# Will this change to a Trainium2 kernel pass its check?

The kernel runs 3 model parts in a row (whispe, codegen350, persimmon) on the 8 cores of one Trainium2 chip. It is written with Tile and Bass and kept as a source tree under src/, which a build step joins into one file. The check builds it, runs it in the instruction-level simulator with the race detector on, and compares the outputs with a reference. The source before the change passes.

## The change

~~~diff
--- a/src/codegen350/plan.py
+++ b/src/codegen350/plan.py
@@ -7,8 +7,8 @@
     | {f"y1{j}": Place(A + 40 * KB + 2 * KB * j, (32, 1024), BF, "hand3", "end") for j in (0, 1)}
 )
 _SMALL = {
-    "a2_nm": Place(A + 44 * KB, (128, 4, 2), BF, "attn2", "attn2"),
-    "a2_rc": Place(A + 44 * KB + 32, (128, 4, 2), F32, "attn2", "attn2"),
+    "a2_nm": Place(A + 48 * KB, (128, 4, 2), BF, "attn2", "attn2"),
+    "a2_rc": Place(A + 48 * KB + 32, (128, 4, 2), F32, "attn2", "attn2"),
     "lm_st": Place(A + 44 * KB + 128, (32, 12), F32, "hand3", "hand3"),
     "lm_mv": Place(A + 44 * KB + 192, (32, 2), F32, "hand3", "hand3"),
     "lm_ve": Place(A + 44 * KB + 224, (32, 8), F32, "hand3", "hand3"),
--- a/src/common/consts.py
+++ b/src/common/consts.py
@@ -2,7 +2,7 @@
 from src.common.types import ALU, AX
 NEG = -(2.0 ** 100)
 LOADED = (16 * 5, 16 * 10, 16 * 5)
-BANK = (6, 4, 0)
+BANK = (6, 0, 2)
 SEMS = ("c_pool", "c_ld0", "c_ld1", "c_ld2", "c_cols", "c_vec", "c_sel")
 IDENT, FILLED, SHAPED = 2, 12, 19
 def _row(k, queue, dst, name, sem):
@@ -18,6 +18,8 @@
     _vectors(k, k.sp, 1)
     for dst, name in (("bo", "whispe_b_o"), ("bd1", "whispe_b_down"), ("bd2", "codegen350_b_down"), ("bd3", "persimmon_b_down")):
         _row(k, k.sp, k.t[dst][:], name, "c_ld1")
+def sp_third(k):
+    k.sp.wait_ge(k.s["a1_av"], 6)
     _vectors(k, k.sp, 2)
 def sp_angles(k):
     for name in ("cos", "sin"):
--- a/src/common/plan.py
+++ b/src/common/plan.py
@@ -1,4 +1,4 @@
-from src.common.arena import CONST, END, RING, B, Place
+from src.common.arena import CONST, END, RING, A, B, Place
 from src.common.types import BF, F32, KB
 _C = CONST
 PLACES = {
@@ -13,8 +13,8 @@
     "spread": Place(_C + 1952, (128, 2, 2, 16, 2), BF),
     "vb": Place(_C + 2208, (128, 8), BF),
     "vrow0": Place(B + 19 * KB, (1, 18 * 128), BF, "start", "norm1"),
-    "vrow1": Place(B + 32 * KB, (1, 40 * 128), BF, "start", "out1"),
-    "vrow2": Place(RING, (1, 40 * 128), BF, "start", "out1"),
+    "vrow1": Place(RING, (1, 40 * 128), BF, "start", "out1"),
+    "vrow2": Place(A + 38 * KB, (1, 40 * 128), BF, "out1", "hand2"),
     "vf": Place(_C + 2432, (128, 104), F32),
     "bv": Place(_C + 2880, (1, 128), BF),
     "hello": Place(_C + 3456, (128, 8, 16), BF),
--- a/src/schedule/first.py
+++ b/src/schedule/first.py
@@ -25,7 +25,10 @@
         stream.issue(k, loads, n)
     consts.sp_angles(k)
     o1.sp_own_rows(k)
-    for n in range(5, 15):
+    for n in range(5, 8):
+        stream.issue(k, loads, n)
+    consts.sp_third(k)
+    for n in range(8, 15):
         stream.issue(k, loads, n)
 def pool(k):
     consts.pool_ident(k)
@@ -34,15 +37,13 @@
     for m in range(6):
         n1.pool_rstd(k, m)
     consts.pool_shape(k)
-    for g in (0, 1):
-        o1.pool_deal(k, g)
-    for g in (0, 1):
-        own.pool_rstd(k, o1.NORM[g])
-        if g:
-            k.pool.wait_ge(k.s["r_e20b"], 16)
-            own.pool_gather(k, o1.NORM[1], "e21", "hall11")
-        else:
-            own.pool_gather_halves(k, o1.NORM[0], "e20", "hall10")
+    o1.pool_deal(k, 0)
+    own.pool_rstd(k, o1.NORM[0])
+    own.pool_gather_halves(k, o1.NORM[0], "e20", "hall10")
+    o1.pool_deal(k, 1)
+    own.pool_rstd(k, o1.NORM[1])
+    k.pool.wait_ge(k.s["r_e20b"], 16)
+    own.pool_gather(k, o1.NORM[1], "e21", "hall11")
     for q in range(4):
         mlp.pool_part(k, q, f"e3{q}", f"land1{q}")
     own.pool_rstd(k, HAND2)
@@ -71,20 +72,21 @@
     n1.lift(k, 5)
     consts.dve_sel(k)
     q1.dve_values(k, 1)
-    consts.dve_columns(k, 1)
-    a1.dve(k)
+    a1.dve_blocks(k)
     u0, u1 = o1.NORM
     own.dve_stats(k, u0)
     own.dve_moments(k, u0)
+    a1.dve_norm(k, 4)
     own.dve_scale(k, u0)
+    a1.dve_norm(k, 5)
     own.dve_lift(k, u0)
     o1.dve_low(k, 0)
+    consts.dve_columns(k, 1)
     own.dve_stats(k, u1)
     own.dve_moments(k, u1)
     own.dve_scale(k, u1)
     own.dve_lift(k, u1)
     o1.dve_low(k, 1)
-    consts.dve_columns(k, 2)
     for g in (0, 1):
         mlp.dve_gain(k, m1.FFN[g])
     for q in range(4):
@@ -95,6 +97,7 @@
     own.dve_stats(k, HAND2)
     own.dve_moments(k, HAND2)
     own.dve_scale(k, HAND2)
+    consts.dve_columns(k, 2)
     own.dve_lift(k, HAND2)
     for q in (4, 5):
         mlp.dve_part(k, q, m1.BANKS[q][1])
@@ -117,11 +120,13 @@
     q1.act_evacuate(k, 0)
     n1.lift(k, 4)
     q1.act_evacuate(k, 1)
-    a1.act(k)
+    a1.act_blocks(k)
     u0, u1 = o1.NORM
     own.act_keep(k, u0)
+    a1.act_lift(k, 4)
     own.act_scale(k, u0)
     own.act_lift(k, u0)
+    a1.act_lift(k, 5)
     own.act_keep(k, u1)
     own.act_scale(k, u1)
     own.act_lift(k, u1)
@@ -163,25 +168,23 @@
     n1.pe_turn(k, 5)
     q1.pe(k, 1)
     q1.pe_values(k, 1)
-    k.pe.wait_ge(k.s["q1_vv"], 1)
+    k.pe.wait_ge(k.s["q1_ev"], 8)
+    k.pe.wait_ge(k.s["q1_pad"], 5)
+    a1.pe_blocks(k)
+    a1.pe_logits(k)
+    k.pe.wait_ge(k.s["a1_mx"], 24)
+    o1.pe(k, 0)
+    a1.pe_mix(k, 4)
+    a1.pe_turn(k, 4)
+    a1.pe_mix(k, 5)
+    own.pe_turn(k, o1.NORM[0])
+    a1.pe_turn(k, 5)
+    k.pe.wait_ge(k.s["ln_lo"], 2)
     consts.pe_columns(k, 1)
-    a1.pe(k)
-    k.pe.wait_ge(k.s["a1_mx"], 24)
-    o1.pe_open(k, 0)
-    a1.pe_last(k, 4)
-    o1.pe_open(k, 1)
-    a1.pe_last(k, 5)
-    for i in (0, 1):
-        o1.pe_half(k, 0, i)
-    o1.pe_half(k, 1, 0)
-    own.pe_turn(k, o1.NORM[0])
-    o1.pe_half(k, 1, 1)
-    k.pe.wait_ge(k.s["ln_lo"], 2)
-    consts.pe_columns(k, 2)
+    o1.pe(k, 1)
     k.pe.wait_ge(k.s["a1_mn"], 6)
     k.pe.wait_ge(k.s["a1_lf"], 6)
     own.pe_turn(k, o1.NORM[1])
-    warm.pe(k, 8, 3)
     big, small = m1.FFN
     k.pe.wait_ge(k.s["ln_lo"], 4)
     k.pe.wait_ge(k.s["ln_ea"], 2)
@@ -192,7 +195,6 @@
             mlp.pe_up(k, big, tile, half)
     k.pe.wait_ge(k.s["w4"], 16)
     k.pe.wait_ge(k.s["ge"], 4)
-    k.pe.wait_ge(k.s["c_vec"], 4)
     for q in range(4):
         if q >= 2:
             k.pe.wait_ge(k.s["da"], q - 1)
@@ -209,6 +211,7 @@
     f1.pe_sum(k, 0)
     for tile in (2, 3):
         mlp.pe_up(k, small, tile)
+    consts.pe_columns(k, 2)
     k.pe.wait_ge(k.s["da"], 4)
     k.pe.wait_ge(k.s["db"], 4)
     own.pe_turn(k, HAND2)
--- a/src/whispe/attention.py
+++ b/src/whispe/attention.py
@@ -2,50 +2,59 @@
 from src.common import warm
 from src.whispe.config import Attn as C
 SEMS = sm.sems(C)
-def pe(k):
-    k.pe.wait_ge(k.s["q1_ev"], 8)
-    k.pe.wait_ge(k.s["q1_vv"], 2)
-    k.pe.wait_ge(k.s["q1_pad"], 5)
+def pe_blocks(k):
     sm.pe_scores(k, C, 0)
-    warm.pe(k, 8, 5)
+    warm.pe(k, 3, 5)
     sm.pe_scores(k, C, 1)
-    warm.pe(k, 5, 5)
-    k.pe.wait_ge(k.s["c_vec"], 3)
-    for b in (0, 1, 2):
+    warm.pe(k, 3, 5)
+    for b in (0, 1):
+        sm.pe_scores(k, C, 2 * b + 2)
         sm.pe_rows(k, C, b)
-        if b < 2:
-            sm.pe_scores(k, C, 2 * b + 2)
         for a in range(6):
             sm.pe_logits(k, C, b, a)
             if b and a == 1:
-                sm.pe_mix(k, C, 2 * b - 2)
-            if b < 2 and a == 2:
+                sm.pe_mix(k, C, 0)
+            if a == 2:
                 sm.pe_scores(k, C, 2 * b + 3)
             if b and a == 3:
-                sm.pe_turn(k, C, 2 * b - 2)
-                sm.pe_mix(k, C, 2 * b - 1)
-        if b:
-            sm.pe_turn(k, C, 2 * b - 1)
-def pe_last(k, n):
+                sm.pe_turn(k, C, 0)
+                sm.pe_mix(k, C, 1)
+    sm.pe_turn(k, C, 1)
+    for n in (2, 3):
+        sm.pe_mix(k, C, n)
+        if n == 2:
+            sm.pe_rows(k, C, 2)
+        sm.pe_turn(k, C, n)
+def pe_logits(k):
+    for a in range(6):
+        sm.pe_logits(k, C, 2, a)
+def pe_mix(k, n):
     sm.pe_mix(k, C, n)
+def pe_turn(k, n):
     sm.pe_turn(k, C, n)
-def dve(k):
+def dve_blocks(k):
     for n in (0, 1, 2, 3):
         sm.dve_max(k, C, n)
     for n in (0, 1):
         sm.dve_max(k, C, n + 4)
         sm.dve_norm(k, C, n)
-    for n in (2, 3, 4, 5):
+    for n in (2, 3):
         sm.dve_norm(k, C, n)
-def act(k):
-    for b in (0, 1, 2):
+def dve_norm(k, n):
+    sm.dve_norm(k, C, n)
+def act_blocks(k):
+    for b in (0, 1):
         sm.act_rows(k, C, b)
         for a in range(6):
             sm.act_exp(k, C, b, a)
             if b and a == 3:
-                sm.act_lift(k, C, 2 * b - 2)
-        if b:
-            sm.act_lift(k, C, 2 * b - 1)
-    for n in (4, 5):
-        sm.act_lift(k, C, n)
+                sm.act_lift(k, C, 0)
+    sm.act_lift(k, C, 1)
+    sm.act_lift(k, C, 2)
+    sm.act_rows(k, C, 2)
+    sm.act_lift(k, C, 3)
+    for a in range(6):
+        sm.act_exp(k, C, 2, a)
+def act_lift(k, n):
+    sm.act_lift(k, C, n)
 
~~~

## Review

The diff moves BANK in src/common/consts.py from (6, 4, 0) to (6, 0, 2), splits off sp_third, and moves the calls of dve_columns and pe_columns. What do the loads, pe_columns and dve_columns in that file wait on and increment, and which PSUM bank does each touch?

~~~text
$ cat -n src/common/consts.py | sed -n '1,80p'
1	from src.common.plan import STEP, VECTORS
2	from src.common.types import ALU, AX
3	NEG = -(2.0 ** 100)
4	LOADED = (16 * 5, 16 * 10, 16 * 5)
5	BANK = (6, 4, 0)
6	SEMS = ("c_pool", "c_ld0", "c_ld1", "c_ld2", "c_cols", "c_vec", "c_sel")
7	IDENT, FILLED, SHAPED = 2, 12, 19
8	def _row(k, queue, dst, name, sem):
9	    queue.dma_start(dst, k.ins[name].rearrange("(o n) -> o n", o=1)).then_inc(k.s[sem], 16)
10	def _vectors(k, queue, step):
11	    for name, parts, cols, first in VECTORS[step]:
12	        at = first - STEP[step]
13	        _row(k, queue, k.t[f"vrow{step}"][:, 128 * at:128 * (at + parts * cols)], name, f"c_ld{step}")
14	def act_early(k):
15	    _vectors(k, k.act, 0)
16	    _row(k, k.act, k.t["bv"][:], "whispe_b_v", "c_ld0")
17	def sp_late(k):
18	    _vectors(k, k.sp, 1)
19	    for dst, name in (("bo", "whispe_b_o"), ("bd1", "whispe_b_down"), ("bd2", "codegen350_b_down"), ("bd3", "persimmon_b_down")):
20	        _row(k, k.sp, k.t[dst][:], name, "c_ld1")
21	    _vectors(k, k.sp, 2)
22	def sp_angles(k):
23	    for name in ("cos", "sin"):
24	        k.sp.dma_start(k.t[name][:], k.ins["codegen350_" + name].rearrange("(p m) d -> p m d", p=128)).then_inc(k.s["c_ld2"], 16)
25	def pe_columns(k, step):
26	    k.pe.wait_ge(k.s[f"c_ld{step}"], LOADED[step])
27	    for name, parts, cols, first in VECTORS[step]:
28	        for x in range(parts * cols):
29	            h, j, at = x // cols, x % cols, first - STEP[step]
30	            row = k.t[f"vrow{step}"][:, 128 * (at + h * cols):128 * (at + h * cols + cols)]
31	            mm = k.pe.matmul(k.bank[BANK[step]][:, at + x:at + x + 1], row[:, j::cols], k.t["ones"][0:1, 0:1], start=True, stop=True)
32	    mm.then_inc(k.s["c_cols"], 1)
33	def dve_columns(k, step):
34	    bank = k.bank[BANK[step]]
35	    k.dve.wait_ge(k.s["c_cols"], step + 1)
36	    k.dve.tensor_copy(k.t["vf"][:, STEP[step]:STEP[step + 1]], bank[:, 0:STEP[step + 1] - STEP[step]]).then_inc(k.s["c_vec"], 1)
37	    if step == 0:
38	        k.dve.tensor_copy(k.t["vb"][:], bank[:, 8:16]).then_inc(k.s["c_vec"], 1)
39	def pool_ident(k):
40	    s = k.s["c_pool"]
41	    k.pool.memset(k.t["ident"][:], 1.0).then_inc(s, 1)
42	    k.pool.wait_ge(s, 1)
43	    k.pool.affine_select(k.t["ident"][:], k.t["ident"][:], [[-1, 128]], ALU.is_equal, 0.0, base=0, channel_multiplier=1).then_inc(s, 1)
44	def pool_fill(k):
45	    t, s = k.t, k.s["c_pool"]
46	    for name, value in (("half", -0.5), ("ones", 1.0), ("sel", 0.0), ("seltmp", 1.0), ("mask", 0.0), ("maskT", 0.0), ("spread", 1.0)):
47	        k.pool.memset(t[name][:], value).then_inc(s, 1)
48	    k.pool.memset(t["swap"][:, :, 0], -1.0).then_inc(s, 1)
49	    k.pool.memset(t["swap"][:, :, 1], 1.0).then_inc(s, 1)
50	    k.pool.memset(t["cosT"][:], 1.0).then_inc(s, 1)
51	def pool_shape(k):
52	    t, s = k.t, k.s["c_pool"]
53	    k.pool.wait_ge(s, FILLED)
54	    k.pool.affine_select(t["seltmp"][:], t["seltmp"][:], [[1, 16], [16, 8]], ALU.is_equal, 0.0, base=0, channel_multiplier=-1).then_inc(s, 1)
55	    for name, sign in (("mask", 1), ("maskT", -1)):
56	        k.pool.affine_select(t[name][:], t[name][:], [[-sign, 128]], ALU.is_ge, NEG, base=0, channel_multiplier=sign).then_inc(s, 1)
57	    for e in (0, 1):
58	        k.pool.affine_select(t["swap"][:, :, e], t["swap"][:, :, e], [[-2, 64]], ALU.is_equal, 0.0, base=e - 1, channel_multiplier=1).then_inc(s, 1)
59	    k.pool.affine_select(t["spread"][:, :, 0], t["spread"][:, :, 0], [[0, 2], [-1, 16], [0, 2]], ALU.is_equal, 0.0, base=0, channel_multiplier=1).then_inc(s, 1)
60	    k.pool.affine_select(t["spread"][:, :, 1], t["spread"][:, :, 1], [[0, 2], [0, 16], [0, 2]], ALU.is_equal, 0.0, base=-16, channel_multiplier=1).then_inc(s, 1)
61	def dve_sel(k):
62	    k.dve.wait_ge(k.s["c_pool"], FILLED + 1)
63	    with k.nc.allow_low_precision("sums of one 1 and zeros"):
64	        k.dve.tensor_reduce(k.t["sel"][:, 80:96], k.t["seltmp"][:], AX.X, ALU.add).then_inc(k.s["c_sel"], 1)
~~~

pe_columns waits c_ld{step}, writes columns of BANK[step] and raises c_cols (lines 26-32); dve_columns waits c_cols and raises c_vec (35-38). Readers of vf and waits on c_vec were not in those lines. The diff drops the waits c_vec 3 and c_vec 4: which lines read vf or wait c_vec, c_cols, c_ld2, and which touch vrow2?

~~~text
$ grep -rnE 'c_vec|"vf"|c_cols|c_ld[12]|vrow|"bd[123]"|"bo"|a1_av"|q1_vv|ln_lo"|dve_gain|def (sp|pool|pe|dve|act)_deal' src
src/bringup/l1.py:49:    bo = row(k, "whispe_b_o", 1024, "bo")
src/common/mlp.py:17:def dve_gain(k, f):
src/common/mlp.py:18:    hall, vf = k.t[f.hall], k.t["vf"]
src/common/mlp.py:19:    k.dve.wait_ge(k.s["c_vec"], 3)
src/common/mlp.py:37:    k.act.wait_ge(k.s["c_vec"], 3)
src/common/mlp.py:43:    k.act.activation(dst, src, ACT.Gelu_apprx_tanh, bias=k.t["vf"][:, f.b_up + tile:f.b_up + tile + 1]).then_inc(k.s["ge"], 1)
src/common/consts.py:6:SEMS = ("c_pool", "c_ld0", "c_ld1", "c_ld2", "c_cols", "c_vec", "c_sel")
src/common/consts.py:13:        _row(k, queue, k.t[f"vrow{step}"][:, 128 * at:128 * (at + parts * cols)], name, f"c_ld{step}")
src/common/consts.py:19:    for dst, name in (("bo", "whispe_b_o"), ("bd1", "whispe_b_down"), ("bd2", "codegen350_b_down"), ("bd3", "persimmon_b_down")):
src/common/consts.py:20:        _row(k, k.sp, k.t[dst][:], name, "c_ld1")
src/common/consts.py:24:        k.sp.dma_start(k.t[name][:], k.ins["codegen350_" + name].rearrange("(p m) d -> p m d", p=128)).then_inc(k.s["c_ld2"], 16)
src/common/consts.py:30:            row = k.t[f"vrow{step}"][:, 128 * (at + h * cols):128 * (at + h * cols + cols)]
src/common/consts.py:32:    mm.then_inc(k.s["c_cols"], 1)
src/common/consts.py:35:    k.dve.wait_ge(k.s["c_cols"], step + 1)
src/common/consts.py:36:    k.dve.tensor_copy(k.t["vf"][:, STEP[step]:STEP[step + 1]], bank[:, 0:STEP[step + 1] - STEP[step]]).then_inc(k.s["c_vec"], 1)
src/common/consts.py:38:        k.dve.tensor_copy(k.t["vb"][:], bank[:, 8:16]).then_inc(k.s["c_vec"], 1)
src/common/plan.py:15:    "vrow0": Place(B + 19 * KB, (1, 18 * 128), BF, "start", "norm1"),
src/common/plan.py:16:    "vrow1": Place(B + 32 * KB, (1, 40 * 128), BF, "start", "out1"),
src/common/plan.py:17:    "vrow2": Place(RING, (1, 40 * 128), BF, "start", "out1"),
src/common/plan.py:18:    "vf": Place(_C + 2432, (128, 104), F32),
src/common/plan.py:23:    "bo": Place(_C + 4 * KB, (1, 1024), BF),
src/common/plan.py:24:    "bd1": Place(END - 4 * KB, (1, 1024), BF),
src/common/plan.py:25:    "bd2": Place(END - 2 * KB, (1, 1024), BF),
src/common/plan.py:26:    "bd3": Place(_C + 6 * KB, (1, 2048), BF),
src/common/ownnorm.py:4:SEMS = ("ln_x", "ln_st", "ln_ag", "ln_ve", "ln_pw", "ln_hi", "ln_nb", "ln_na", "ln_nc", "ln_tp", "ln_ea", "ln_eb", "ln_lo")
src/whispe/fold.py:7:    k.dve.wait_ge(k.s["c_vec"], 2)
src/whispe/fold.py:9:        k.dve.tensor_scalar_mul(k.t["wf1"][:, :, c], k.t["wqkv1"][:, :, c], k.t["vf"][:, g + c:g + c + 1]).then_inc(k.s["q1_wf"], 1)
src/whispe/fold.py:13:    k.pe.wait_ge(k.s["c_vec"], 2)
src/whispe/fold.py:22:    vf, bank = k.t["vf"], k.bank[7]
src/whispe/fold.py:24:    k.act.wait_ge(k.s["c_vec"], 2)
src/whispe/outproj.py:13:def pool_deal(k, g):
src/whispe/outproj.py:24:        k.pe.matmul(out, k.t["ones"][0:1, 0:OWN[g]], k.t["bo"][:, cols], start=True, stop=False)
src/whispe/outproj.py:45:        k.dve.tensor_tensor(k.t["x1l"][r, cols], k.bank[4 * g + i][r, :], k.t["x1h"][r, cols], ALU.subtract).then_inc(k.s["ln_lo"], 1)
src/whispe/finish.py:9:        k.pe.matmul(out, k.t["ones"][0:1, 0:OWN[g]], k.t["bd1"][:, cols], start=True, stop=False)
src/whispe/attention.py:7:    k.pe.wait_ge(k.s["q1_vv"], 2)
src/whispe/attention.py:13:    k.pe.wait_ge(k.s["c_vec"], 3)
src/whispe/qkv.py:3:SEMS = ("q1_mm", "q1_ev", "q1_vv", "q1_pad")
src/whispe/qkv.py:45:    k.dve.tensor_copy(k.t["v1"][:, a:b, :, 0:64], src).then_inc(k.s["q1_vv"], 1)
src/persimmon/up.py:7:def dve_gain(k):
src/persimmon/up.py:8:    vf, g, b = k.t["vf"], COL["persimmon_g_m"], COL["persimmon_b_m"]
(52 lines in all)
~~~

dve_gain and the gelu lift in src/common/mlp.py wait c_vec 3 themselves (lines 19, 37); dve_low reads bank 4*g+i and raises ln_lo (outproj.py:45). The schedule's order decides who stands ahead of the moved columns. What is the order on sp and pool in src/schedule/first.py around the hunks?

~~~text
$ cat -n src/schedule/first.py | sed -n '1,80p'
1	from src.codegen350 import attention as a2
2	from src.codegen350 import finish as f2
3	from src.codegen350 import mlp as m2
4	from src.codegen350 import qkv as q2
5	from src.codegen350 import tables as tb
6	from src.common import consts, exchange, mlp, stream, warm
7	from src.common import ownnorm as own
8	from src.common import softmax as sm
9	from src.schedule.common import HAND2, end
10	from src.whispe import attention as a1
11	from src.whispe import finish as f1
12	from src.whispe import fold
13	from src.whispe import mlp as m1
14	from src.whispe import norm_in as n1
15	from src.whispe import outproj as o1
16	from src.whispe import qkv as q1
17	def sp(k, loads):
18	    for m in (0, 1, 2, 3):
19	        n1.sp_tokens(k, m)
20	    stream.issue(k, loads, 0)
21	    for m in (4, 5):
22	        n1.sp_tokens(k, m)
23	    consts.sp_late(k)
24	    for n in (1, 2, 3, 4):
25	        stream.issue(k, loads, n)
26	    consts.sp_angles(k)
27	    o1.sp_own_rows(k)
28	    for n in range(5, 15):
29	        stream.issue(k, loads, n)
30	def pool(k):
31	    consts.pool_ident(k)
32	    consts.pool_fill(k)
33	    exchange.hello(k)
34	    for m in range(6):
35	        n1.pool_rstd(k, m)
36	    consts.pool_shape(k)
37	    for g in (0, 1):
38	        o1.pool_deal(k, g)
39	    for g in (0, 1):
40	        own.pool_rstd(k, o1.NORM[g])
41	        if g:
42	            k.pool.wait_ge(k.s["r_e20b"], 16)
43	            own.pool_gather(k, o1.NORM[1], "e21", "hall11")
44	        else:
45	            own.pool_gather_halves(k, o1.NORM[0], "e20", "hall10")
46	    for q in range(4):
47	        mlp.pool_part(k, q, f"e3{q}", f"land1{q}")
48	    own.pool_rstd(k, HAND2)
49	    own.pool_gather_halves(k, HAND2, "e4", "hall2")
50	    k.pool.wait_ge(k.s["r_e4b"], 16)
51	    for q in (4, 5):
52	        mlp.pool_part(k, q, f"e3{q}", f"land1{q}")
53	    f1.pool_collect(k, 0)
54	    for q in (6, 7):
55	        mlp.pool_part(k, q, f"e5{m2.PIECES[q][0]}", f"land2{m2.PIECES[q][0]}")
56	def dve(k):
57	    q1.dve_pads(k)
58	    n1.dve_moments(k, 0)
59	    n1.dve_moments(k, 1)
60	    n1.dve_scale(k, 0)
61	    n1.dve_moments(k, 2)
62	    consts.dve_columns(k, 0)
63	    n1.dve_moments(k, 3)
64	    n1.lift(k, 1)
65	    fold.dve(k)
66	    n1.lift(k, 3)
67	    n1.dve_moments(k, 4)
68	    n1.dve_moments(k, 5)
69	    n1.dve_scale(k, 5)
70	    q1.dve_values(k, 0)
71	    n1.lift(k, 5)
72	    consts.dve_sel(k)
73	    q1.dve_values(k, 1)
74	    consts.dve_columns(k, 1)
75	    a1.dve(k)
76	    u0, u1 = o1.NORM
77	    own.dve_stats(k, u0)
78	    own.dve_moments(k, u0)
79	    own.dve_scale(k, u0)
80	    own.dve_lift(k, u0)
~~~

The first half of src/schedule/first.py holds the sp and pool order. The PE and ACT hunks of the diff lie further down in the same file. What follows HAND2 on DVE and ACT there?

~~~text
$ cat -n src/schedule/first.py | sed -n '81,160p'
81	    o1.dve_low(k, 0)
82	    own.dve_stats(k, u1)
83	    own.dve_moments(k, u1)
84	    own.dve_scale(k, u1)
85	    own.dve_lift(k, u1)
86	    o1.dve_low(k, 1)
87	    consts.dve_columns(k, 2)
88	    for g in (0, 1):
89	        mlp.dve_gain(k, m1.FFN[g])
90	    for q in range(4):
91	        mlp.dve_part(k, q, m1.BANKS[q][1])
92	        if q == 2:
93	            tb.dve_tables(k)
94	    q2.dve_pads(k)
95	    own.dve_stats(k, HAND2)
96	    own.dve_moments(k, HAND2)
97	    own.dve_scale(k, HAND2)
98	    own.dve_lift(k, HAND2)
99	    for q in (4, 5):
100	        mlp.dve_part(k, q, m1.BANKS[q][1])
101	    mlp.dve_gain(k, m2.FFN)
102	    for n in (0, 1):
103	        q2.dve_products(k, n)
104	    q2.dve_values(k)
105	    a2.dve(k)
106	    for q in (6, 7):
107	        mlp.dve_part(k, q, m2.PIECES[q][1][1])
108	def act(k):
109	    consts.act_early(k)
110	    n1.act_scale(k, 1)
111	    n1.lift(k, 0)
112	    n1.act_scale(k, 2)
113	    n1.act_scale(k, 3)
114	    n1.lift(k, 2)
115	    fold.act(k)
116	    n1.act_scale(k, 4)
117	    q1.act_evacuate(k, 0)
118	    n1.lift(k, 4)
119	    q1.act_evacuate(k, 1)
120	    a1.act(k)
121	    u0, u1 = o1.NORM
122	    own.act_keep(k, u0)
123	    own.act_scale(k, u0)
124	    own.act_lift(k, u0)
125	    own.act_keep(k, u1)
126	    own.act_scale(k, u1)
127	    own.act_lift(k, u1)
128	    for tile in range(4):
129	        mlp.act_gelu(k, m1.FFN[0], tile)
130	    for q in range(4):
131	        mlp.act_part(k, q, m1.BANKS[q][0])
132	        if q < 2:
133	            tb.act_turned(k, q)
134	    for tile in (0, 1):
135	        mlp.act_gelu(k, m1.FFN[1], tile)
136	    own.act_keep(k, HAND2)
137	    own.act_scale(k, HAND2)
138	    own.act_lift(k, HAND2)
139	    for tile in (2, 3):
140	        mlp.act_gelu(k, m1.FFN[1], tile)
141	    for q in (4, 5):
142	        mlp.act_part(k, q, m1.BANKS[q][0])
143	    q2.act_values(k)
144	    for n in (0, 1):
145	        q2.act_turned(k, n)
146	    a2.act(k)
147	    for tile in range(4):
148	        mlp.act_gelu(k, m2.FFN, tile)
149	        sm.act_lift(k, a2.C, tile)
150	    for q in (6, 7):
151	        mlp.act_part(k, q, m2.PIECES[q][1][0])
152	def pe(k):
153	    k.pe.wait_ge(k.s["c_pool"], 12)
154	    n1.pe_turn(k, 0)
155	    consts.pe_columns(k, 0)
156	    for m in (1, 2, 3):
157	        n1.pe_turn(k, m)
158	    fold.pe(k)
159	    warm.pe(k, 2, 2)
160	    q1.pe(k, 0)
~~~

The sp, DVE and ACT orders are printed, and BANKS of the parts not. The earlier list of c_vec and ln_lo lines stopped at 40 of 52, so files under src/schedule were not shown; HAND2 comes from src/schedule/common.py. Which lines there name HAND2, and how are the loads released?

~~~text
$ grep -rnE . src/schedule/common.py
1:from src.codegen350 import attention as a2
2:from src.codegen350 import finish as f2
3:from src.codegen350 import mlp as m2
4:from src.codegen350 import qkv as q2
5:from src.codegen350 import tables as tb
6:from src.common import consts, mlp, ownnorm
7:from src.common.sems import PARTS, RING
8:from src.persimmon import down as d3
9:from src.persimmon import finish as f3
10:from src.persimmon import up as u3
11:from src.whispe import attention as a1
12:from src.whispe import finish as f1
13:from src.whispe import fold
14:from src.whispe import mlp as m1
15:from src.whispe import norm_in as n1
16:from src.whispe import outproj as o1
17:from src.whispe import qkv as q1
18:LOCAL = RING + PARTS + ("sent", "end1", "end2", "end3") + consts.SEMS + ownnorm.SEMS + mlp.SEMS
19:LOCAL += n1.SEMS + fold.SEMS + q1.SEMS + a1.SEMS + o1.SEMS + f1.SEMS + tb.SEMS + q2.SEMS + a2.SEMS + f2.SEMS + u3.SEMS + f3.SEMS
20:REMOTE = ("r_hello",) + o1.REMOTE + m1.REMOTE + f1.REMOTE + q2.REMOTE + m2.REMOTE + f2.REMOTE + u3.REMOTE + d3.REMOTE + f3.REMOTE
21:HAND2 = ownnorm.Own(2, (0, 64), (6, 7), (2, 3), "y0", "own2", "ln")
22:def end(k, name):
23:    for engine in (k.pe, k.act, k.dve, k.pool):
24:        engine.drain().then_inc(k.s[name], 1)
~~~

src/schedule/common.py shows no release of the loads, but line 21 gives HAND2 banks (6, 7) and (2, 3), while the diff puts the step 2 columns in bank 2 between pe_up and own.pe_turn(HAND2). Which of those banks do pe_turn and dve_lift of src/common/ownnorm.py write and read, and with what waits?

~~~text
$ cat -n src/common/ownnorm.py | sed -n '1,80p'
1	from typing import NamedTuple
2	from src.common.exchange import gather
3	from src.common.types import ACT, ALU, BF, EPS
4	SEMS = ("ln_x", "ln_st", "ln_ag", "ln_ve", "ln_pw", "ln_hi", "ln_nb", "ln_na", "ln_nc", "ln_tp", "ln_ea", "ln_eb", "ln_lo")
5	class Own(NamedTuple):
6	    u: int
7	    rows: tuple
8	    x: tuple
9	    turned: tuple
10	    keep: str
11	    own: str
12	    scratch: str
13	    @property
14	    def r(self):
15	        return slice(*self.rows)
16	def dve_stats(k, o):
17	    st = k.t[o.scratch + "_st"]
18	    k.dve.wait_ge(k.s["ln_x"], 2 * o.u + 1)
19	    k.dve.bn_stats(st[o.r, 0:6], k.bank[o.x[0]][o.r, :])
20	    k.dve.wait_ge(k.s["ln_x"], 2 * o.u + 2)
21	    k.dve.bn_stats(st[o.r, 6:12], k.bank[o.x[1]][o.r, :]).then_inc(k.s["ln_st"], 1)
22	def dve_moments(k, o):
23	    mv, ve = k.t[o.scratch + "_mv"], k.t[o.scratch + "_ve"]
24	    k.dve.wait_ge(k.s["ln_st"], o.u + 1)
25	    k.dve.bn_aggr(mv[o.r], k.t[o.scratch + "_st"][o.r]).then_inc(k.s["ln_ag"], 1)
26	    k.dve.wait_ge(k.s["ln_ag"], o.u + 1)
27	    k.dve.tensor_scalar_add(ve[o.r, 0:1], mv[o.r, 1:2], EPS).then_inc(k.s["ln_ve"], 1)
28	def pool_rstd(k, o):
29	    k.pool.wait_ge(k.s["ln_ve"], o.u + 1)
30	    rs, ve = k.t[o.scratch + "_rs"], k.t[o.scratch + "_ve"]
31	    k.pool.tensor_tensor(rs[o.r, 0:1], ve[o.r, 0:1], k.t["half"][o.r, 0:1], ALU.pow).then_inc(k.s["ln_pw"], 1)
32	def act_keep(k, o):
33	    k.act.wait_ge(k.s["ln_st"], o.u + 1)
34	    for i in (0, 1):
35	        k.act.copy(k.t[o.keep][o.r, 512 * i:512 * i + 512], k.bank[o.x[i]][o.r, :]).then_inc(k.s["ln_hi"], 1)
36	def dve_scale(k, o):
37	    mv, rs, nb = (k.t[o.scratch + x] for x in ("_mv", "_rs", "_nb"))
38	    k.dve.wait_ge(k.s["ln_pw"], o.u + 1)
39	    k.dve.tensor_scalar(nb[o.r, 0:1], mv[o.r, 0:1], rs[o.r, 0:1], -1.0, ALU.mult, ALU.mult).then_inc(k.s["ln_nb"], 1)
40	    k.dve.wait_ge(k.s["ln_hi"], 2 * o.u + 1)
41	    k.dve.tensor_scalar(k.t[o.scratch + "_n"][o.r, 0:512], k.bank[o.x[0]][o.r, :], mv[o.r, 0:1], rs[o.r, 0:1], ALU.subtract, ALU.mult).then_inc(k.s["ln_na"], 1)
42	def act_scale(k, o):
43	    if o.u:
44	        k.act.wait_ge(k.s["ln_tp"], 2 * o.u)
45	    k.act.wait_ge(k.s["ln_nb"], o.u + 1)
46	    rs, nb = k.t[o.scratch + "_rs"], k.t[o.scratch + "_nb"]
47	    k.act.activation(k.t[o.scratch + "_n"][o.r, 512:1024], k.bank[o.x[1]][o.r, :], ACT.Identity, bias=nb[o.r, 0:1], scale=rs[o.r, 0:1]).then_inc(k.s["ln_nc"], 1)
48	def pe_turn(k, o):
49	    k.pe.wait_ge(k.s["ln_na"], o.u + 1)
50	    k.pe.wait_ge(k.s["ln_nc"], o.u + 1)
51	    n, ng = k.t[o.scratch + "_n"], o.rows[1] - o.rows[0]
52	    for c in range(8):
53	        out = k.bank[o.turned[c // 4]][:].bitcast(BF)[:, ng * (c % 4):ng * (c % 4) + ng]
54	        tp = k.pe.transpose(out, n[o.r, c::8], k.t["ident"][o.r, o.r])
55	        if c % 4 == 3:
56	            tp.then_inc(k.s["ln_tp"], 1)
57	def act_lift(k, o):
58	    ng = o.rows[1] - o.rows[0]
59	    k.act.wait_ge(k.s["ln_tp"], 2 * o.u + 1)
60	    src = k.bank[o.turned[0]][:].bitcast(BF)[:, 0:4 * ng].rearrange("p (c t) -> p c t", c=4)
61	    k.act.copy(k.t[o.own][:, 0:4], src).then_inc(k.s["ln_ea"], 1)
62	def dve_lift(k, o):
63	    ng = o.rows[1] - o.rows[0]
64	    k.dve.wait_ge(k.s["ln_tp"], 2 * o.u + 2)
65	    src = k.bank[o.turned[1]][:].bitcast(BF)[:, 0:4 * ng].rearrange("p (c t) -> p c t", c=4)
66	    k.dve.tensor_copy(k.t[o.own][:, 4:8], src).then_inc(k.s["ln_eb"], 1)
67	def pool_gather(k, o, name, hall):
68	    k.pool.wait_ge(k.s["ln_ea"], o.u + 1)
69	    k.pool.wait_ge(k.s["ln_eb"], o.u + 1)
70	    gather(k, name, k.t[hall][:].rearrange("p r c t -> p r (c t)"), k.t[o.own][:].rearrange("p c t -> p (c t)"))
71	def pool_gather_halves(k, o, name, hall):
72	    n = 4 * (o.rows[1] - o.rows[0])
73	    dst, src = k.t[hall][:].rearrange("p r c t -> p r (c t)"), k.t[o.own][:].rearrange("p c t -> p (c t)")
74	    for half, lifted in enumerate(("ln_ea", "ln_eb")):
75	        k.pool.wait_ge(k.s[lifted], o.u + 1)
76	        gather(k, name + "ab"[half], dst[:, :, n * half:n * half + n], src[:, n * half:n * half + n])
~~~

HAND2 turns into bank 2 (lines 53-54) after ln_na 3 and ln_nc 3 (49-50); ln_na comes from dve_scale (41), which the new DVE order puts ahead of dve_columns(2). That read of bank 2 looks unguarded. Hazards left: a queue blocked on a1_av or pool_deal, bank 0 under NORM, rows at RING and A + 38 KB. What do NORM, pe and pool_deal in src/whispe/outproj.py use and wait for?

~~~text
$ cat -n src/whispe/outproj.py | sed -n '1,50p'
1	from concourse import bass
2	from src.common.exchange import deal
3	from src.common.ownnorm import Own
4	from src.common.types import ALU
5	from src.whispe.config import OWN, ROWS
6	SEMS = ("xo",)
7	REMOTE = ("r_e10", "r_e11")
8	NORM = tuple(Own(g, ROWS[g], (4 * g, 4 * g + 1), (4 * g + 2, 4 * g + 3), "x1h", f"own1{g}", "ln") for g in (0, 1))
9	def sp_own_rows(k):
10	    pid = k.sp.partition_id()
11	    for j in range(3):
12	        k.sp.dma_start(k.t["xo"][32 * j:32 * j + 32], k.ins["whispe_x"][bass.ds(pid * 32 + 256 * j, 32), :]).then_inc(k.s["xo"], 16)
13	def pool_deal(k, g):
14	    k.pool.wait_ge(k.s["a1_lf"], 6 if g else 4)
15	    deal(k, f"e1{g}", k.t[f"mixR1{g}"][:], k.t[f"mixT1{g}"][:])
16	def pe_open(k, g):
17	    r = slice(*ROWS[g])
18	    if g == 0:
19	        k.pe.wait_ge(k.s["xo"], 48)
20	    else:
21	        k.pe.wait_ge(k.s["a1_ex"], 18)
22	    for i in (0, 1):
23	        out, cols = k.bank[4 * g + i][r, :], slice(512 * i, 512 * i + 512)
24	        k.pe.matmul(out, k.t["ones"][0:1, 0:OWN[g]], k.t["bo"][:, cols], start=True, stop=False)
25	        k.pe.matmul(out, k.t["ident"][0:r.stop, r], k.t["xo"][0:r.stop, cols], start=False, stop=False)
26	def pe_half(k, g, i):
27	    r, cols = slice(*ROWS[g]), slice(512 * i, 512 * i + 512)
28	    if g == 0 and i == 0:
29	        k.pe.wait_ge(k.s["w1"], 16)
30	        k.pe.wait_ge(k.s["w2"], 16)
31	    if i == 0:
32	        k.pe.wait_ge(k.s[f"r_e1{g}"], 16)
33	    for c in range(8):
34	        mm = k.pe.matmul(k.bank[4 * g + i][r, :], k.t[f"mixR1{g}"][:, c], k.t[f"wo1{c // 4}"][:, c % 4, cols], start=False, stop=c == 7)
35	    mm.then_inc(k.s["ln_x"], 1)
36	def pe(k, g):
37	    pe_open(k, g)
38	    pe_half(k, g, 0)
39	    pe_half(k, g, 1)
40	def dve_low(k, g):
41	    r = slice(*ROWS[g])
42	    k.dve.wait_ge(k.s["ln_nc"], g + 1)
43	    for i in (0, 1):
44	        cols = slice(512 * i, 512 * i + 512)
45	        k.dve.tensor_tensor(k.t["x1l"][r, cols], k.bank[4 * g + i][r, :], k.t["x1h"][r, cols], ALU.subtract).then_inc(k.s["ln_lo"], 1)
~~~

The outproj.py lines hold pool_deal and NORM, which the diff reorders on POOL. Tiles at RING and at A + 38 to 48 KB decide whether vrow1 and vrow2 share bytes with live tiles. Which tiles are placed against RING or at those offsets of A, and with which first and last phases?

~~~text
$ grep -rnE 'Place\((A|RING)|RING *=|PHASES|^ORDER|def issue|"start"' src
src/common/arena.py:5:STAGES = ("start", "norm1", "qkv1", "attn1", "out1", "mlp1", "hand2", "qkv2", "attn2", "mlp2", "hand3", "mlp3", "end")
src/common/arena.py:10:    first: str = "start"
src/common/stream.py:19:def issue(k, loads, n):
src/common/plan.py:15:    "vrow0": Place(B + 19 * KB, (1, 18 * 128), BF, "start", "norm1"),
src/common/plan.py:16:    "vrow1": Place(B + 32 * KB, (1, 40 * 128), BF, "start", "out1"),
src/common/plan.py:17:    "vrow2": Place(RING, (1, 40 * 128), BF, "start", "out1"),
src/common/plan.py:31:    "y0": Place(RING + 8 * KB, (96, 1024), BF, "hand2", "end"),
src/common/plan.py:32:} | {f"part{i}": Place(RING + 2 * KB * i, (128, 1024), BF, "mlp1", "end") for i in range(4)}
src/common/sems.py:1:RING = tuple(f"w{i}" for i in range(10))
src/whispe/config.py:12:    (_QKV, "start", "qkv1"),
src/whispe/config.py:13:    (_WO[:1], "start", "out1"),
src/whispe/config.py:14:    (_WO[1:], "start", "out1"),
src/whispe/config.py:15:    ((("wu1", _ALL, "whispe_w_up", "(p k) n -> p k n", dict(p=128), (), (128, 8, 512)),), "start", "hand2"),
src/whispe/config.py:16:    ((("wd1", _ALL, "whispe_w_down", "(p f) n -> p f n", dict(p=128), (), (128, 4, 1024)),), "start", "hand2"),
src/whispe/plan.py:5:    {f"x{m}": Place(_a + 2 * KB * m, (128, 1024), BF, "start", "norm1") for m in range(6)}
src/whispe/plan.py:6:    | {f"n{m}": Place(_a + 12 * KB + 2 * KB * m, (128, 1024), BF, "start", "norm1") for m in range(3)}
src/whispe/plan.py:8:    | {f"{n}1{h}": Place(_a + 30 * KB + 1536 * i, (128, 768), BF, "start", "attn1")
src/whispe/plan.py:11:        "v1": Place(_a + 36 * KB, (128, 6, 2, 66), BF, "start", "attn1"),
src/whispe/plan.py:15:        "n1_st": Place(_a + 51 * KB, (128, 6, 12), F32, "start", "norm1"),
src/whispe/plan.py:16:        "n1_mv": Place(_a + 51 * KB + 288, (128, 6, 2), F32, "start", "norm1"),
src/whispe/plan.py:17:        "n1_ve": Place(_a + 51 * KB + 352, (128, 8), F32, "start", "norm1"),
src/whispe/plan.py:18:        "n1_rs": Place(_a + 51 * KB + 384, (128, 8), F32, "start", "norm1"),
src/whispe/plan.py:19:        "n1_nb": Place(_a + 51 * KB + 576, (128, 8), F32, "start", "norm1"),
src/whispe/plan.py:20:        "qb1": Place(_a + 51 * KB + 608, (128, 2), F32, "start", "qkv1"),
src/whispe/plan.py:21:        "vb1": Place(_a + 51 * KB + 640, (1, 128), BF, "start", "qkv1"),
src/whispe/plan.py:22:        "wf1": Place(_b + 13 * KB, (128, 3, 8, 128), BF, "start", "qkv1"),
src/whispe/plan.py:32:        "xo": Place(_b + 3 * KB, (96, 1024), BF, "start", "out1"),
src/persimmon/config.py:5:    (_UP[0:1], "start", "mlp3", (("mg", 8),)),
src/persimmon/config.py:6:    (_UP[1:2], "start", "mlp3", (("mg", 8),)),
src/persimmon/plan.py:6:    "hT3": Place(A + 9 * KB, (128, 16, 256), BF, "hand3", "mlp3"),
src/persimmon/plan.py:13:    "got21": Place(A + KB, (64, 8, 512), BF, "hand3", "end"),
src/schedule/ends.py:16:    done = {(k.s["end1"], 4): _all(k, places, "start", "mlp2", but=("land20", "land21", "wd33", "y10", "y11", "hT3")) + [k.d["y00"][:, :]]}
src/codegen350/config.py:6:    (_QKVO, "start", "mlp2"),
src/codegen350/config.py:7:    ((("wu2", _ALL, "codegen350_w_up", "(p k) n -> p k n", dict(p=128), (), (128, 8, 512)),), "start", "mlp2"),
src/codegen350/config.py:8:    ((("wd2", _ALL, "codegen350_w_down", "(p f) n -> p f n", dict(p=128), (), (128, 4, 1024)),), "start", "mlp2"),
src/codegen350/plan.py:4:    {f"{n}2{h}": Place(A + 13 * KB + KB * i, (128, 512), BF, "hand2", "attn2") for i, (n, h) in enumerate((n, h) for n in "qk" for h in (0, 1))}
src/codegen350/plan.py:5:    | {n: Place(A + 9 * KB + KB * i, (128, 512), BF, "qkv2", "qkv2") for i, n in enumerate(("qC", "qS", "kC", "kS"))}
src/codegen350/plan.py:6:    | {f"land2{m}": Place(A + 32 * KB + 2 * KB * m, (128, 1024), BF, "mlp2", "hand3") for m in range(4)}
src/codegen350/plan.py:7:    | {f"y1{j}": Place(A + 40 * KB + 2 * KB * j, (32, 1024), BF, "hand3", "end") for j in (0, 1)}
src/codegen350/plan.py:10:    "a2_nm": Place(A + 44 * KB, (128, 4, 2), BF, "attn2", "attn2"),
(56 lines in all)
~~~

The tile list, cut off after 40 of 56 lines, shows part of what lies in A. The new SP order puts a wait for a1_av 6 after stream.issue of loads 5 to 7, and vrow1 now lies at RING until pe_columns(1). What does issue in src/common/stream.py wait for before it overwrites a slot of the ring?

~~~text
$ cat -n src/common/stream.py | sed -n '1,60p'
1	from typing import NamedTuple
2	from src.common.arena import SLOT, SLOTS, WEIGHTS, Place
3	from src.common.types import BF
4	class Load(NamedTuple):
5	    parts: tuple
6	    first: str
7	    last: str
8	    credit: tuple = ()
9	def places(loads):
10	    out = {}
11	    for n, load in enumerate(loads):
12	        at = WEIGHTS + SLOT * (n % SLOTS)
13	        for name, *_, shape in load.parts:
14	            if name not in out:
15	                out[name] = Place(at, shape, BF, load.first, load.last)
16	                at += out[name].bytes
17	        assert at <= WEIGHTS + SLOT * (n % SLOTS + 1), n
18	    return out
19	def issue(k, loads, n):
20	    load = loads[n]
21	    for name, value in load.credit:
22	        k.sp.wait_ge(k.s[name], value)
23	    for name, to, source, pattern, sizes, cut, _ in load.parts:
24	        view = k.ins[source].rearrange(pattern, **sizes)
25	        k.sp.dma_start(k.t[name][to], view[cut]).then_inc(k.s[f"w{n % SLOTS}"], 16)
~~~

issue's own code waits for the credits of a load only (stream.py:21-22), and pool_deal for a1_lf 4 or 6 (outproj.py:14); NORM keeps banks 0-3 and 4-7. The order on PE between pe_columns(2) and own.pe_turn(HAND2) decides the bank 2 hazard. Which waits and which writers of banks 0 and 2 stand around them in src/schedule/first.py?

~~~text
$ cat -n src/schedule/first.py | sed -n '160,225p'
160	    q1.pe(k, 0)
161	    n1.pe_turn(k, 4)
162	    q1.pe_values(k, 0)
163	    n1.pe_turn(k, 5)
164	    q1.pe(k, 1)
165	    q1.pe_values(k, 1)
166	    k.pe.wait_ge(k.s["q1_vv"], 1)
167	    consts.pe_columns(k, 1)
168	    a1.pe(k)
169	    k.pe.wait_ge(k.s["a1_mx"], 24)
170	    o1.pe_open(k, 0)
171	    a1.pe_last(k, 4)
172	    o1.pe_open(k, 1)
173	    a1.pe_last(k, 5)
174	    for i in (0, 1):
175	        o1.pe_half(k, 0, i)
176	    o1.pe_half(k, 1, 0)
177	    own.pe_turn(k, o1.NORM[0])
178	    o1.pe_half(k, 1, 1)
179	    k.pe.wait_ge(k.s["ln_lo"], 2)
180	    consts.pe_columns(k, 2)
181	    k.pe.wait_ge(k.s["a1_mn"], 6)
182	    k.pe.wait_ge(k.s["a1_lf"], 6)
183	    own.pe_turn(k, o1.NORM[1])
184	    warm.pe(k, 8, 3)
185	    big, small = m1.FFN
186	    k.pe.wait_ge(k.s["ln_lo"], 4)
187	    k.pe.wait_ge(k.s["ln_ea"], 2)
188	    k.pe.wait_ge(k.s["ln_eb"], 2)
189	    k.pe.wait_ge(k.s["w3"], 16)
190	    for half in (0, 1):
191	        for tile in range(4):
192	            mlp.pe_up(k, big, tile, half)
193	    k.pe.wait_ge(k.s["w4"], 16)
194	    k.pe.wait_ge(k.s["ge"], 4)
195	    k.pe.wait_ge(k.s["c_vec"], 4)
196	    for q in range(4):
197	        if q >= 2:
198	            k.pe.wait_ge(k.s["da"], q - 1)
199	            k.pe.wait_ge(k.s["db"], q - 1)
200	        mlp.pe_down(k, big, q, m1.BANKS[q])
201	        if q == 0:
202	            tb.pe_turn(k)
203	        if q == 2:
204	            tb.pe_spread(k)
205	    k.pe.wait_ge(k.s["tb_out"], 2)
206	    f1.pe_residual(k, 0)
207	    for tile in (0, 1):
208	        mlp.pe_up(k, small, tile)
209	    f1.pe_sum(k, 0)
210	    for tile in (2, 3):
211	        mlp.pe_up(k, small, tile)
212	    k.pe.wait_ge(k.s["da"], 4)
213	    k.pe.wait_ge(k.s["db"], 4)
214	    own.pe_turn(k, HAND2)
215	    k.pe.wait_ge(k.s["ge"], 8)
216	    mlp.pe_down(k, small, 0, m1.BANKS[4])
217	    warm.pe(k, 3, 4)
218	    k.pe.wait_ge(k.s["da"], 5)
219	    k.pe.wait_ge(k.s["db"], 5)
220	    mlp.pe_down(k, small, 1, m1.BANKS[5])
221	    warm.pe(k, 3, 4)
222	    k.pe.wait_ge(k.s["da"], 6)
223	    k.pe.wait_ge(k.s["db"], 6)
224	    k.pe.wait_ge(k.s["w5"], 64)
225	    for half in (0, 1):
~~~

Around HAND2 the PE order bears waits on da and db, and in the new DVE order mlp.dve_part of q = 0 to 3 stands ahead of dve_columns(2). Which instructions in src/common/mlp.py raise da and db, and could either count reach 4 only after dve_columns(2) has read bank 2?

~~~text
$ cat -n src/common/mlp.py | sed -n '1,80p'
1	from typing import NamedTuple
2	from src.common.exchange import deal_rows
3	from src.common.types import ACT, ALU
4	SEMS = ("mg", "up", "ge", "dn", "da", "db")
5	class Ffn(NamedTuple):
6	    u: int
7	    tokens: int
8	    hall: str
9	    arrival: tuple
10	    gain: int
11	    bias: int
12	    wu: str
13	    b_up: int
14	    ubanks: tuple
15	    hid: str
16	    wd: str
17	def dve_gain(k, f):
18	    hall, vf = k.t[f.hall], k.t["vf"]
19	    k.dve.wait_ge(k.s["c_vec"], 3)
20	    for c in range(8):
21	        if c % 4 == 0:
22	            k.dve.wait_ge(k.s["r_" + f.arrival[c // 4]], 16)
23	        part = hall[:, :, c, :]
24	        g, b = vf[:, f.gain + c:f.gain + c + 1], vf[:, f.bias + c:f.bias + c + 1]
25	        k.dve.tensor_scalar(part, part, g, b, ALU.mult, ALU.add).then_inc(k.s["mg"], 1)
26	def pe_up(k, f, tile, half=None):
27	    bank, col = f.ubanks[tile]
28	    out = k.bank[bank][:, col:col + 8 * f.tokens].rearrange("p (r t) -> p r t", r=8)
29	    for c in range(8) if half is None else range(4 * half, 4 * half + 4):
30	        if tile == 0:
31	            k.pe.wait_ge(k.s["mg"], 8 * f.u + c + 1)
32	        mm = k.pe.matmul(out, k.t[f.wu][:, c, tile::4], k.t[f.hall][:, :, c, :], start=c == 0, stop=c == 7)
33	    if half != 0:
34	        mm.then_inc(k.s["up"], 1)
35	def act_gelu(k, f, tile):
36	    bank, col = f.ubanks[tile]
37	    k.act.wait_ge(k.s["c_vec"], 3)
38	    last = max(i for i in range(4) if f.ubanks[i][0] == bank)
39	    k.act.wait_ge(k.s["up"], 4 * f.u + last + 1)
40	    n = f.tokens // 16
41	    src = k.bank[bank][:, col:col + 8 * f.tokens].rearrange("p (r m i) -> p r m i", r=8, m=n)
42	    dst = k.t[f.hid][:, tile].rearrange("p m (r i) -> p r m i", r=8)
43	    k.act.activation(dst, src, ACT.Gelu_apprx_tanh, bias=k.t["vf"][:, f.b_up + tile:f.b_up + tile + 1]).then_inc(k.s["ge"], 1)
44	def pe_down(k, f, m, banks, extra=None):
45	    hid, wd = k.t[f.hid], k.t[f.wd]
46	    for half in (0, 1):
47	        cols, out = slice(512 * half, 512 * half + 512), k.bank[banks[half]][:]
48	        for i in range(4):
49	            mm = k.pe.matmul(out, hid[:, i, m], wd[:, i, cols], start=i == 0, stop=i == 3 and extra is None)
50	        if extra is not None:
51	            mm = k.pe.matmul(out, extra[0], extra[1][:, cols], start=False, stop=True)
52	        mm.then_inc(k.s["dn"], 1)
53	def act_part(k, q, bank):
54	    k.act.wait_ge(k.s["dn"], 2 * q + 1)
55	    if 4 <= q < 8:
56	        k.act.wait_ge(k.s[f"p{q % 4}"], 16)
57	    k.act.copy(k.t[f"part{q % 4}"][:, 0:512], k.bank[bank][:]).then_inc(k.s["da"], 1)
58	def dve_part(k, q, bank):
59	    k.dve.wait_ge(k.s["dn"], 2 * q + 2)
60	    if 4 <= q < 8:
61	        k.dve.wait_ge(k.s[f"p{q % 4}"], 16)
62	    k.dve.tensor_copy(k.t[f"part{q % 4}"][:, 512:1024], k.bank[bank][:]).then_inc(k.s["db"], 1)
63	def pool_part(k, q, name, land):
64	    k.pool.wait_ge(k.s["da"], q + 1)
65	    k.pool.wait_ge(k.s["db"], q + 1)
66	    deal_rows(k, name, k.t[land][:], k.t[f"part{q % 4}"][:], f"p{q % 4}")
~~~

The earlier list of places cut off after 40 of 56 lines and showed only some tiles of src/whispe/plan.py, with v1 at 36 KB of its base. vrow2 now takes A + 38 to 48 KB from stage out1 to hand2. Which tiles of src/whispe/plan.py lie in those bytes and until which stage?

~~~text
$ cat -n src/whispe/plan.py | sed -n '1,50p'
1	from src.common.arena import A, B, Place
2	from src.common.types import BF, F32, KB
3	_a, _b = A, B
4	PLACES = (
5	    {f"x{m}": Place(_a + 2 * KB * m, (128, 1024), BF, "start", "norm1") for m in range(6)}
6	    | {f"n{m}": Place(_a + 12 * KB + 2 * KB * m, (128, 1024), BF, "start", "norm1") for m in range(3)}
7	    | {"hT": Place(_a + 18 * KB, (128, 8, 768), BF, "norm1", "qkv1")}
8	    | {f"{n}1{h}": Place(_a + 30 * KB + 1536 * i, (128, 768), BF, "start", "attn1")
9	       for i, (n, h) in enumerate((n, h) for n in "qk" for h in (0, 1))}
10	    | {
11	        "v1": Place(_a + 36 * KB, (128, 6, 2, 66), BF, "start", "attn1"),
12	        "pT10": Place(_a + 38 * KB, (128, 2, 1536), BF, "attn1", "attn1"),
13	        "pT11": Place(_a + 44 * KB, (128, 2, 1536), BF, "attn1", "attn1"),
14	        "mix1": Place(_a + 50 * KB, (128, 2, 128), BF, "attn1", "attn1"),
15	        "n1_st": Place(_a + 51 * KB, (128, 6, 12), F32, "start", "norm1"),
16	        "n1_mv": Place(_a + 51 * KB + 288, (128, 6, 2), F32, "start", "norm1"),
17	        "n1_ve": Place(_a + 51 * KB + 352, (128, 8), F32, "start", "norm1"),
18	        "n1_rs": Place(_a + 51 * KB + 384, (128, 8), F32, "start", "norm1"),
19	        "n1_nb": Place(_a + 51 * KB + 576, (128, 8), F32, "start", "norm1"),
20	        "qb1": Place(_a + 51 * KB + 608, (128, 2), F32, "start", "qkv1"),
21	        "vb1": Place(_a + 51 * KB + 640, (1, 128), BF, "start", "qkv1"),
22	        "wf1": Place(_b + 13 * KB, (128, 3, 8, 128), BF, "start", "qkv1"),
23	        "a1_mx": Place(_a + 51 * KB + 416, (128, 6, 2, 2), F32, "attn1", "attn1"),
24	        "a1_nm": Place(_a + 51 * KB + 512, (128, 6, 2), BF, "attn1", "attn1"),
25	        "a1_rc": Place(_a + 51 * KB + 544, (128, 6, 2), F32, "attn1", "attn1"),
26	    }
27	    | {
28	        "mixT10": Place(_b, (128, 8, 64), BF, "attn1", "out1"),
29	        "mixT11": Place(_b + 1024, (128, 8, 32), BF, "attn1", "out1"),
30	        "mixR10": Place(_b + 1536, (128, 8, 64), BF, "attn1", "out1"),
31	        "mixR11": Place(_b + 2560, (128, 8, 32), BF, "attn1", "out1"),
32	        "xo": Place(_b + 3 * KB, (96, 1024), BF, "start", "out1"),
33	        "x1h": Place(_b + 5 * KB, (96, 1024), BF, "out1", "hand3"),
34	        "x1l": Place(_b + 7 * KB, (96, 1024), BF, "out1", "hand3"),
35	        "ln_n": Place(_b + 9 * KB, (96, 1024), BF, "out1", "hand2"),
36	        "own10": Place(_b + 11 * KB, (128, 8, 64), BF, "out1", "mlp1"),
37	        "own11": Place(_b + 12 * KB, (128, 8, 32), BF, "out1", "mlp1"),
38	        "hall10": Place(_b + 13 * KB, (128, 8, 8, 64), BF, "out1", "mlp1"),
39	        "hall11": Place(_b + 21 * KB, (128, 8, 8, 32), BF, "out1", "hand2"),
40	        "hid10": Place(_b + 25 * KB, (128, 4, 4, 128), BF, "mlp1", "mlp1"),
41	        "hid11": Place(_b + 29 * KB, (128, 4, 2, 128), BF, "mlp1", "hand2"),
42	        "ln_st": Place(_b + 31 * KB, (96, 12), F32, "out1", "hand2"),
43	        "ln_mv": Place(_b + 31 * KB + 64, (96, 2), F32, "out1", "hand2"),
44	        "ln_ve": Place(_b + 31 * KB + 96, (96, 8), F32, "out1", "hand2"),
45	        "ln_rs": Place(_b + 31 * KB + 128, (96, 8), F32, "out1", "hand2"),
46	        "ln_nb": Place(_b + 31 * KB + 160, (96, 8), F32, "out1", "hand2"),
47	    }
48	    | {f"land1{q}": Place(_b + 32 * KB + 2 * KB * q, (128, 1024), BF, "mlp1", "hand2" if q < 4 else "hand3") for q in range(6)}
49	)
~~~

With the diff applied, the PE order has no other wait between the calls of pe_columns(2) and own.pe_turn(HAND2) than da 4 and db 4. The mlp.py lines show da and db come from act_part and dve_part of q = 0 to 3, ahead of dve_columns(2), and whispe/plan.py puts pT10 and pT11 in A + 38 to 50 KB. Does the check report the bank 2 overlap as a data race?

## Verdict

1. The change moves step 2 columns to bank 2, late on PE, with dve_columns(2) between dve_scale and dve_lift of HAND2. The old code used bank 0 and waited c_vec 4 (first.py:195).
2. Bank 2: pe_columns(2) writes it and raises c_cols (consts.py:31-32); dve_columns(2) reads it (35-36). HAND2 turns into bank 2 (schedule/common.py:21, ownnorm.py:53-54). Before that PE waits da 4, db 4 (first.py:212-213), ln_na 3 and ln_nc 3 (ownnorm.py:49-50). On DVE, db 4 and ln_na 3 precede dve_columns(2); ln_nc 3 follows ln_nb 3 (45, 39), also earlier. So the transpose can overwrite bank 2 during the read. This fires.
3. Bank 0: pe_columns(1) follows ln_lo 2, and pe_turn's ln_nc 1 covers act_keep. pe_up follows ln_lo 4, raised on DVE after dve_columns(1). NORM[1] uses banks 4 to 7 (outproj.py:8). Closed.
4. vrow1 takes vrow2's old place and stage, read at the same point after ln_lo 2. Closed on these lines.
5. vrow2 shares bytes of partition 0 with pT10 and part of pT11 (whispe/plan.py:12-13); a1_av 6 likely follows their last read, but its increment was not read. Open, smaller.
6. Queues: pool_deal(1) waits a1_lf 6, ahead of which ACT needs ln_tp 1 and PE order, reachable; credits of loads 5 to 7 and a2_nm's new place were not fully read. Open, smaller.

Forecast: data race.

## The check

~~~text
tile_stack_whispe_codegen350_persimmon.py: 39 modules, 1676 lines
E   concourse.bass_interp.WorkerRaceCondition: Worker process crashed during simulation: 1 (exit code 1), 2 (exit code 1), 3 (exit code 1), 4 (exit code 1), 5 (exit code 1), 6 (exit code 1), 7 (exit code 1), 8 (exit code 1)
E   Worker 1 raised bass_rust.PsumBankConflict: PSUM bank conflict (core 0): PE WRITE(bank2) and the earlier DVE READ(bank2) both use PSUM bank 2, partitions 0-31, and nothing orders them: the earlier instruction is DVE instruction #136 and engine PE is only synchronized with DVE instructions through #135. Two engines may not access one 2048-byte PSUM bank within the same 32-partition quadrant at the same time, reads included and whether or not their bytes overlap (here partitions 0-127 on DVE and 0-127 on PE): the bank is one single-ported RAM per partition and the hardware does not arbitrate. On trn2 the NEFF runs to completion and NRT reports TRAINIUM_NC_ERROR_TYPE_PSUM_COLLISION (NRT_EXEC_COMPLETED_WITH_ERR, code 1004), a colliding read can return corrupted data and a colliding Activation or DVE write is mostly dropped; measured for every pairing of a PE write, an Activation read or write and a DVE read or write in one block, clean across quadrants and across banks. Order the two with a semaphore wait, or put them on different banks. (neuron-cc's scheduler fences such pairs, in a
E   Prior Instruction I-867 : DVE TensorCopy wait:S[c_cols]>=3 out=[dt.float32@timed_kernel/vf_107_set+58:[[104, 128], [1, 40]]] in=[dt.float32@bank2_set:[[512, 128], [1, 40]]]  update:S[c_vec]++1 layer=timed_kernel
E   Current Instruction I-1673 :  PE Matmult wait:S[ln_nc]>=3 out=[dt.bfloat16@bank2_set:[[1024, 128], [1, 64]]] in=[dt.bfloat16@timed_kernel/ident_94_set:[[128, 64], [1, 64]], dt.bfloat16@timed_kernel/ln_n_180_set:[[1024, 64], [8, 128]]] start_tensor_calc=True stop_tensor_calc=True is_transpose=True tile_size=(64, 128) tile_position=(0, 0)  layer=timed_kernel
E   Prior READ AP: PhysicalAccessPattern(ap=[[512, 128], [1, 40]], offset=0, dtype=dt.float32, dynamic_ap_info=None, memref='bank2', memsetref='bank2_set', shape_register=None, bass_ap=None)
E   Current WRITE AP: PhysicalAccessPattern(ap=[[1024, 128], [1, 64]], offset=0, dtype=dt.bfloat16, dynamic_ap_info=None, memref='bank2', memsetref='bank2_set', shape_register=None, bass_ap=None)
E   Prior Instruction Traceback:
E     File "test_sim_stack_whispe_codegen350_persimmon.py", line 1161, in test_tile_stack_whispe_codegen350_persimmon
E       _rtest()
E     File "test_sim_stack_whispe_codegen350_persimmon.py", line 867, in test_tile_stack_whispe_codegen350_persimmon
E       _ret = tile_stack_whispe_codegen350_persimmon_kernel(tc, ins, outs)
E     File "src/main.py:38, in tile_stack_whispe_codegen350_persimmon_kernel
E       schedule_first__emit(k, loads)
E     File "src/schedule/first.py:254, in schedule_first__emit
E       schedule_first__dve(k)
E     File "src/schedule/first.py:100, in schedule_first__dve
E       common_consts__dve_columns(k, 2)
E     File "src/common/consts.py:38, in common_consts__dve_columns
E       k.dve.tensor_copy(k.t["vf"][:, common_plan__STEP[step]:common_plan__STEP[step + 1]], bank[:, 0:common_plan__STEP[step + 1] - common_plan__STEP[step]]).then_inc(k.s["c_vec"], 1)
E   Current Instruction Traceback:
E     File "test_sim_stack_whispe_codegen350_persimmon.py", line 1161, in test_tile_stack_whispe_codegen350_persimmon
E       _rtest()
E     File "test_sim_stack_whispe_codegen350_persimmon.py", line 867, in test_tile_stack_whispe_codegen350_persimmon
E       _ret = tile_stack_whispe_codegen350_persimmon_kernel(tc, ins, outs)
E     File "src/main.py:38, in tile_stack_whispe_codegen350_persimmon_kernel
E       schedule_first__emit(k, loads)
E     File "src/schedule/first.py:255, in schedule_first__emit
E       schedule_first__pe(k)
E     File "src/schedule/first.py:217, in schedule_first__pe
E       common_ownnorm__pe_turn(k, schedule_common__HAND2)
E     File "src/common/ownnorm.py:54, in common_ownnorm__pe_turn
E       tp = k.pe.transpose(out, n[o.r, c::8], k.t["ident"][o.r, o.r])
E   (The other workers' errors are in this exception's `raised`, and on stderr.)
1 failed
~~~

## Finding the cause

The check reports the bank 2 overlap: PE's transpose against DVE's read, PE synchronized only through DVE instruction 135, with the read at 136. pe_columns(2) stands ahead of the waits da 4 and db 4 as well. Which banks do BANKS and FFN of src/whispe/mlp.py use, so could bank 2 still be in use there?

~~~text
$ cat -n src/whispe/mlp.py | sed -n '1,40p'
1	from src.common.mlp import Ffn
2	from src.common.plan import COL
3	REMOTE = ("r_e20a", "r_e20b", "r_e21") + tuple(f"r_e3{q}" for q in range(6))
4	_VEC = (COL["whispe_g_m"], COL["whispe_b_m"], "wu1", COL["whispe_b_up"])
5	FFN = (
6	    Ffn(0, 64, "hall10", ("e20a", "e20b"), *_VEC, ((4, 0), (5, 0), (6, 0), (7, 0)), "hid10", "wd1"),
7	    Ffn(1, 32, "hall11", ("e21", "e21"), *_VEC, ((4, 0), (4, 256), (5, 0), (5, 256)), "hid11", "wd1"),
8	)
9	BANKS = ((0, 1), (2, 3), (0, 1), (2, 3), (0, 1), (0, 1))
~~~

The FFN and BANKS tables of src/whispe/mlp.py name the banks around HAND2. What does the changed src/schedule/first.py hold around the call that the message gives as line 217?

~~~text
$ cat -n src/schedule/first.py | sed -n '164,240p'
164	    warm.pe(k, 2, 2)
165	    q1.pe(k, 0)
166	    n1.pe_turn(k, 4)
167	    q1.pe_values(k, 0)
168	    n1.pe_turn(k, 5)
169	    q1.pe(k, 1)
170	    q1.pe_values(k, 1)
171	    k.pe.wait_ge(k.s["q1_ev"], 8)
172	    k.pe.wait_ge(k.s["q1_pad"], 5)
173	    a1.pe_blocks(k)
174	    a1.pe_logits(k)
175	    k.pe.wait_ge(k.s["a1_mx"], 24)
176	    o1.pe(k, 0)
177	    a1.pe_mix(k, 4)
178	    a1.pe_turn(k, 4)
179	    a1.pe_mix(k, 5)
180	    own.pe_turn(k, o1.NORM[0])
181	    a1.pe_turn(k, 5)
182	    k.pe.wait_ge(k.s["ln_lo"], 2)
183	    consts.pe_columns(k, 1)
184	    o1.pe(k, 1)
185	    k.pe.wait_ge(k.s["a1_mn"], 6)
186	    k.pe.wait_ge(k.s["a1_lf"], 6)
187	    own.pe_turn(k, o1.NORM[1])
188	    big, small = m1.FFN
189	    k.pe.wait_ge(k.s["ln_lo"], 4)
190	    k.pe.wait_ge(k.s["ln_ea"], 2)
191	    k.pe.wait_ge(k.s["ln_eb"], 2)
192	    k.pe.wait_ge(k.s["w3"], 16)
193	    for half in (0, 1):
194	        for tile in range(4):
195	            mlp.pe_up(k, big, tile, half)
196	    k.pe.wait_ge(k.s["w4"], 16)
197	    k.pe.wait_ge(k.s["ge"], 4)
198	    for q in range(4):
199	        if q >= 2:
200	            k.pe.wait_ge(k.s["da"], q - 1)
201	            k.pe.wait_ge(k.s["db"], q - 1)
202	        mlp.pe_down(k, big, q, m1.BANKS[q])
203	        if q == 0:
204	            tb.pe_turn(k)
205	        if q == 2:
206	            tb.pe_spread(k)
207	    k.pe.wait_ge(k.s["tb_out"], 2)
208	    f1.pe_residual(k, 0)
209	    for tile in (0, 1):
210	        mlp.pe_up(k, small, tile)
211	    f1.pe_sum(k, 0)
212	    for tile in (2, 3):
213	        mlp.pe_up(k, small, tile)
214	    consts.pe_columns(k, 2)
215	    k.pe.wait_ge(k.s["da"], 4)
216	    k.pe.wait_ge(k.s["db"], 4)
217	    own.pe_turn(k, HAND2)
218	    k.pe.wait_ge(k.s["ge"], 8)
219	    mlp.pe_down(k, small, 0, m1.BANKS[4])
220	    warm.pe(k, 3, 4)
221	    k.pe.wait_ge(k.s["da"], 5)
222	    k.pe.wait_ge(k.s["db"], 5)
223	    mlp.pe_down(k, small, 1, m1.BANKS[5])
224	    warm.pe(k, 3, 4)
225	    k.pe.wait_ge(k.s["da"], 6)
226	    k.pe.wait_ge(k.s["db"], 6)
227	    k.pe.wait_ge(k.s["w5"], 64)
228	    for half in (0, 1):
229	        q2.pe(k, half)
230	    k.pe.wait_ge(k.s["w6"], 16)
231	    mlp.pe_up(k, m2.FFN, 0)
232	    for n in (0, 1):
233	        q2.pe_rotate(k, n)
234	    q2.pe_values(k)
235	    mlp.pe_up(k, m2.FFN, 1)
236	    a2.pe_first_scores(k)
237	    k.pe.wait_ge(k.s["ln_na"], 3)
238	    k.pe.wait_ge(k.s["ln_nc"], 3)
239	    mlp.pe_up(k, m2.FFN, 2)
240	    a2.pe_block(k, 0)
~~~

The changed PE list gives the waits before the transposes of HAND2. Between f1.pe_sum and the columns the residual banks and semaphores of src/whispe/finish.py matter, since dve_stats of HAND2 waits for them ahead of dve_columns(2). Which banks and waits do pe_residual and pe_sum use there?

~~~text
$ cat -n src/whispe/finish.py | sed -n '1,40p'
1	from src.common.exchange import collect
2	from src.whispe.config import OWN, ROWS
3	SEMS = ("y0_x", "y0_a", "y0_b")
4	REMOTE = ("r_y00", "r_y01")
5	def pe_residual(k, g):
6	    r = slice(*ROWS[g])
7	    for i in (0, 1):
8	        out, cols = k.bank[6 + i][r, :], slice(512 * i, 512 * i + 512)
9	        k.pe.matmul(out, k.t["ones"][0:1, 0:OWN[g]], k.t["bd1"][:, cols], start=True, stop=False)
10	        for x in ("x1h", "x1l"):
11	            k.pe.matmul(out, k.t["ident"][0:r.stop, r], k.t[x][0:r.stop, cols], start=False, stop=False)
12	def pe_sum(k, g):
13	    r, n, first = slice(*ROWS[g]), OWN[g] // 16, 4 * g
14	    for m in range(n):
15	        k.pe.wait_ge(k.s[f"r_e3{first + m}"], 16)
16	        for i in (0, 1):
17	            sel = k.t["sel"][:, 80 - 16 * m:80 - 16 * m + OWN[g]]
18	            mm = k.pe.matmul(k.bank[6 + i][r, :], sel, k.t[f"land1{first + m}"][:, 512 * i:512 * i + 512], start=False, stop=m == n - 1)
19	            if m == n - 1:
20	                mm.then_inc(k.s["y0_x" if g else "ln_x"], 1)
21	def act_rows(k):
22	    r = slice(*ROWS[1])
23	    k.act.wait_ge(k.s["y0_x"], 1)
24	    k.act.copy(k.t["y0"][r, 0:512], k.bank[6][r, :]).then_inc(k.s["y0_a"], 1)
25	def dve_rows(k):
26	    r = slice(*ROWS[1])
27	    k.dve.wait_ge(k.s["y0_x"], 2)
28	    k.dve.tensor_copy(k.t["y0"][r, 512:1024], k.bank[7][r, :]).then_inc(k.s["y0_b"], 1)
29	def pool_collect(k, g):
30	    if g == 0:
31	        k.pool.wait_ge(k.s["ln_hi"], 6)
32	    else:
33	        k.pool.wait_ge(k.s["y0_a"], 1)
34	        k.pool.wait_ge(k.s["y0_b"], 1)
35	    collect(k, f"y0{g}", k.d[f"y0{g}"][:, :], k.t["y0"][slice(*ROWS[g]), :])
36	def store(k, g):
37	    j0, n = 2 * g, 2 - g
38	    out = k.outs[0].rearrange("(j c i) d -> j c i d", j=3, c=8)
39	    src = k.d[f"y0{g}"][:, :].rearrange("(c j i) d -> j c i d", c=8, j=n)
40	    for j in range(n):
~~~

BANKS[3] is (2, 3), so act_part(3) reads bank 2 ahead of pe_columns(2), and f1.pe_sum(0) waits r_e33 (finish.py:15) in between; finish.py shows banks 6 and 7 for the residual. Which tiles of the changed src/codegen350/plan.py share bytes with vrow2 at A + 38 to 48 KB or with a2_nm at A + 48 KB?

~~~text
$ cat -n src/codegen350/plan.py | sed -n '1,40p'
1	from src.common.arena import A, Place
2	from src.common.types import BF, F32, KB
3	_TILES = (
4	    {f"{n}2{h}": Place(A + 13 * KB + KB * i, (128, 512), BF, "hand2", "attn2") for i, (n, h) in enumerate((n, h) for n in "qk" for h in (0, 1))}
5	    | {n: Place(A + 9 * KB + KB * i, (128, 512), BF, "qkv2", "qkv2") for i, n in enumerate(("qC", "qS", "kC", "kS"))}
6	    | {f"land2{m}": Place(A + 32 * KB + 2 * KB * m, (128, 1024), BF, "mlp2", "hand3") for m in range(4)}
7	    | {f"y1{j}": Place(A + 40 * KB + 2 * KB * j, (32, 1024), BF, "hand3", "end") for j in (0, 1)}
8	)
9	_SMALL = {
10	    "a2_nm": Place(A + 48 * KB, (128, 4, 2), BF, "attn2", "attn2"),
11	    "a2_rc": Place(A + 48 * KB + 32, (128, 4, 2), F32, "attn2", "attn2"),
12	    "lm_st": Place(A + 44 * KB + 128, (32, 12), F32, "hand3", "hand3"),
13	    "lm_mv": Place(A + 44 * KB + 192, (32, 2), F32, "hand3", "hand3"),
14	    "lm_ve": Place(A + 44 * KB + 224, (32, 8), F32, "hand3", "hand3"),
15	    "lm_rs": Place(A + 44 * KB + 256, (32, 8), F32, "hand3", "hand3"),
16	    "lm_nb": Place(A + 44 * KB + 288, (32, 8), F32, "hand3", "hand3"),
17	    "lm_n": Place(A + 46 * KB, (32, 1024), BF, "hand3", "hand3"),
18	}
19	PLACES = _TILES | _SMALL | {
20	    "own2": Place(A, (128, 8, 64), BF, "hand2", "qkv2"),
21	    "hall2": Place(A + KB, (128, 8, 8, 64), BF, "hand2", "mlp2"),
22	    "vT": Place(A + 17 * KB, (128, 512), BF, "qkv2", "qkv2"),
23	    "v2": Place(A + 18 * KB, (128, 4, 2, 66), BF, "hand2", "attn2"),
24	    "pT20": Place(A + 20 * KB, (128, 2, 896), BF, "attn2", "attn2"),
25	    "pT21": Place(A + 24 * KB, (128, 2, 384), BF, "attn2", "attn2"),
26	    "mix2": Place(A + 26 * KB, (128, 2, 128), BF, "attn2", "attn2"),
27	    "mixT2": Place(A + 27 * KB, (128, 4, 128), BF, "attn2", "mlp2"),
28	    "hid2": Place(A + 28 * KB, (128, 4, 4, 128), BF, "mlp2", "mlp2"),
29	}
~~~

The codegen350 plan gives the later tiles in A. The wait for a1_av 6 in sp_third still has no printed increment, though vrow2 shares bytes of partition 0 with pT10. Which lines of src/common/softmax.py raise the av and mn counts, and which read the pT tiles?

~~~text
$ grep -rnE '_av|_mn|_lf|pT|def ' src/common/softmax.py
4:def sems(c):
6:def first_run(c, b):
8:def pe_scores(k, c, n):
20:def dve_max(k, c, n):
34:def pe_rows(k, c, b):
48:def act_rows(k, c, b):
54:def pe_logits(k, c, b, a):
70:def act_exp(k, c, b, a):
75:        k.act.wait_ge(k.s[c.p + "_av"], 2 * b - 2)
77:    k.act.activation(k.t[f"pT{c.layer}{b % 2}"][:, h, col:col + width], k.bank[c.lbanks[r % 2]][:, 0:width], ACT.Exp, scale=SCALE).then_inc(k.s[c.p + "_ex"], 1)
78:def pe_mix(k, c, n):
80:    pT, v, bank = k.t[f"pT{c.layer}{b % 2}"], k.t[f"v{c.layer}"], k.bank[c.mbank]
83:        k.pe.wait_ge(k.s[c.p + "_mn"], n)
87:            mm = k.pe.matmul(bank[:, 128 * h:128 * h + 65], pT[:, h, p:p + 128], v[:, kt, h, 0:65], start=kt == 0, stop=kt == c.keys[n][-1])
88:    mm.then_inc(k.s[c.p + "_av"], 1)
89:def dve_norm(k, c, n):
91:    k.dve.wait_ge(k.s[c.p + "_av"], n + 1)
97:    k.dve.tensor_tensor(out, bank[:, :, 0:64], rc[:, n].unsqueeze(2).broadcast_to([128, 2, 64]), ALU.mult).then_inc(k.s[c.p + "_mn"], 1)
98:def pe_turn(k, c, n):
99:    k.pe.wait_ge(k.s[c.p + "_mn"], n + 1)
101:        k.pe.wait_ge(k.s[c.p + "_lf"], n)
103:def act_lift(k, c, n):
106:    k.act.copy(out, k.bank[c.tbank][:].bitcast(BF)[:, 0:128].rearrange(pattern, **sizes)).then_inc(k.s[c.p + "_lf"], 1)
~~~

In src/common/softmax.py the mix matmuls read pT (lines 80, 87) and the last of each mix raises a1_av (88), so vrow2's load is behind the sixth mix; the codegen350 plan puts no a2 tile but a2_nm and a2_rc at A + 48 KB. Does a wait for c_vec 4 before the transposes of HAND2 cure the bank 2 conflict?

The message names PE's first transpose of own.pe_turn(HAND2) (ownnorm.py:54, first.py:217) writing bank 2 while the DVE copy of consts.dve_columns(k, 2) (first.py:100) reads it. On PE the calls are pe_columns(2), waits da 4 and db 4, then pe_turn with ln_na 3 and ln_nc 3. DVE raises ln_na 3 in dve_scale(HAND2), one call ahead of dve_columns(2); ln_nc 3 needs ln_nb 3, which is earlier still, and db 4 comes from the part of q = 3. So PE is synchronized through DVE instruction 135 and the read is 136. The change set it off with BANK[2] = 2, which HAND2.turned also uses, the late place of dve_columns(2), and the removal of the old wait for c_vec 4.

~~~diff
--- a/src/schedule/first.py
+++ b/src/schedule/first.py
@@ -214,6 +214,7 @@
     consts.pe_columns(k, 2)
     k.pe.wait_ge(k.s["da"], 4)
     k.pe.wait_ge(k.s["db"], 4)
+    k.pe.wait_ge(k.s["c_vec"], 4)
     own.pe_turn(k, HAND2)
     k.pe.wait_ge(k.s["ge"], 8)
     mlp.pe_down(k, small, 0, m1.BANKS[4])
~~~

The check likely passes. c_vec gets 2 at step 0, 1 at step 1 and 1 at step 2, so 4 means the bank 2 copy is done. dve_columns(2) needs c_cols 3, which PE raises earlier, and DVE's preceding calls need no later PE work, so no deadlock is expected.

~~~text
tile_stack_whispe_codegen350_persimmon.py: 39 modules, 1677 lines
Relative error of output 0 in the simulator: 3.503e-03
Relative error of output 1 in the simulator: 4.930e-03
Relative error of output 2 in the simulator: 5.715e-03
1 passed
~~~

## Why

The change puts the step 2 columns in bank 2 (BANK in src/common/consts.py), which HAND2 also names for its transposes (src/schedule/common.py:21). On DVE, dve_columns(2) reads that bank and stands after dve_scale(HAND2), which raises ln_na 3. Before the first transpose of HAND2, PE waited for da 4, db 4, ln_na 3 and ln_nc 3, and none of these depended on that read. The check raised PsumBankConflict: PE was synchronized with DVE through instruction 135, while the read was 136. Adding a wait for c_vec 4 before own.pe_turn(HAND2), with nothing else altered, made the check pass.

For the step 2 columns, the two passing versions had PE wait for c_vec 4 before pe_down or pe_turn wrote their bank again, and the failing version had no such wait before pe_turn.

Read before the verdict: src/common/consts.py:1-80, src/schedule/first.py:1-80, src/schedule/first.py:81-160, src/common/ownnorm.py:1-80, src/whispe/outproj.py:1-50, src/common/stream.py:1-60, src/schedule/first.py:160-225, src/common/mlp.py:1-80, src/whispe/plan.py:1-50.
